# Will this change to a Trainium2 kernel pass its check?

The kernel runs 3 model parts in a row (aimv2, helium, llama1b) on the 8 cores of one Trainium2 chip. It is written with Tile and Bass and kept as a source tree under src/, which a build step joins into one file. The check builds it, runs it in the instruction-level simulator with the race detector on, and compares the outputs with a reference. The source before the change passes.

## The change

~~~diff
--- a/src/order.py
+++ b/src/order.py
@@ -1,5 +1,5 @@
 ORDER = [
-    ("columns", 0), ("load", 23, False), ("columns", 1), ("a.residual",), ("zero", 0), ("zero", 1), ("zero", 2),
+    ("columns", 0), ("load", 8, False), ("columns", 1), ("load", 11, False), ("a.residual",), ("zero", 0), ("zero", 1), ("zero", 2),
     ("warm", 8, 7), ("g.turn", 0), ("a.squares", 0), ("a.squares", 1), ("a.squares", 2), ("a.squares", 3),
     ("warm", 2, 7), ("a.root", 0), ("a.scale", 0), ("a.root", 1), ("a.turn", 0), ("warm", 7, 7), ("a.scale", 1),
     ("a.root", 2), ("a.scale", 2), ("a.turn", 1), ("warm", 1, 7), ("a.root", 3), ("a.scale", 3), ("a.turn", 2),
@@ -9,7 +9,7 @@
     ("a.turn_p", 2, "dve"), ("a.scores", 0), ("a.mix", 2), ("a.norm", 3), ("a.turn_p", 3, "act"), ("a.norm", 0),
     ("a.mix", 3), ("a.turn_p", 0, "dve"), ("a.mix", 0), ("g.turn", 1), ("consts",), ("h.fold", 0), ("h.fold", 1),
     ("h.fold", 2), ("warm", 14, 3), ("core",), ("a.project", 1), ("a.sums_x1", 1), ("a.project", 3), ("a.project", 2),
-    ("a.sums_x1", 3), ("a.sums_x1", 2), ("h.fold", 3), ("h.fold", 4), ("h.fold", 5), ("a.gate", 1), ("load", 1),
+    ("a.sums_x1", 3), ("a.sums_x1", 2), ("h.fold", 3), ("h.fold", 4), ("h.fold", 5), ("a.gate", 1), ("load", 4), ("load", 1),
     ("load", 1), ("a.root_x1", 1), ("a.up", 1), ("load", 1), ("a.activate", 1), ("a.root_x1", 2), ("a.finish", 1),
     ("h.fold", 6), ("load", 3), ("load", 1), ("a.gate", 2), ("load", 1), ("a.root_x1", 3), ("a.up", 2), ("load", 1),
     ("a.activate", 2), ("a.turn_hid", 1), ("a.gate", 3), ("a.finish", 2), ("h.fold", 7), ("a.down", 1),
~~~

## Review

The diff splits the step ("load", 23, False) in src/order.py into 8 and 11, and adds a ("load", 4) before the later loads. Which code in src/ handles the "load" step and its third element, and where is ORDER consumed?

~~~text
$ grep -rnE '"load"|ORDER|def load|\.load\(|loads' src
src/main.py:3:from src.order import ORDER
src/main.py:21:        arena = Arena(tc, stack, BUFFERS, ORDER)
src/main.py:25:        schedule.run(kit, ORDER)
src/common/arena.py:31:def loading(first, end, order):
src/common/arena.py:34:        if step[0] == "load":
src/common/stream.py:10:    def load(self, count, gated=True):
src/common/stream.py:24:        assert next(self.chunks, None) is None, "the order leaves loads out"
src/common/columns.py:13:def load(kit, group):
src/order.py:1:ORDER = [
src/order.py:2:    ("columns", 0), ("load", 23, False), ("columns", 1), ("a.residual",), ("zero", 0), ("zero", 1), ("zero", 2),
src/order.py:12:    ("a.sums_x1", 3), ("a.sums_x1", 2), ("h.fold", 3), ("h.fold", 4), ("h.fold", 5), ("a.gate", 1), ("load", 1),
src/order.py:13:    ("load", 1), ("a.root_x1", 1), ("a.up", 1), ("load", 1), ("a.activate", 1), ("a.root_x1", 2), ("a.finish", 1),
src/order.py:14:    ("h.fold", 6), ("load", 3), ("load", 1), ("a.gate", 2), ("load", 1), ("a.root_x1", 3), ("a.up", 2), ("load", 1),
src/order.py:20:    ("a.sums_y", 3), ("load", 3), ("h.multiply", 0), ("h.root", 1), ("h.rotate", 0), ("h.multiply", 1), ("load", 3),
src/order.py:21:    ("h.turn", 0), ("a.rows", 3, "act"), ("h.rotate", 1), ("h.scores", 0, 1), ("h.scores", 0, 0), ("load", 1),
src/order.py:23:    ("h.turn_p", 0, 0, "dve"), ("h.scores", 1, 0), ("load", 1), ("l.turn_keys", 4, "dve"), ("h.mix", 0),
src/order.py:26:    ("h.norm", 1, 1), ("h.turn_p", 1, 0, "dve"), ("load", 1), ("a.turn_hid", 0), ("load", 2), ("h.scores", 2, 0),
src/order.py:27:    ("h.project", 0), ("h.norm", 2, 0), ("load", 1), ("h.turn_p", 1, 1, "act"), ("l.prepare",), ("h.scores", 2, 1),
src/order.py:30:    ("l.turn_keys", 7, "act"), ("load", 1), ("l.spread",), ("a.fold", 0), ("h.send_mix", 2), ("l.score",),
src/order.py:31:    ("l.softmax",), ("h.project", 1), ("load", 1), ("l.turn",), ("h.write", 0), ("l.own",), ("h.send", 1), ("l.mix",),
src/steps.py:5:from src.aimv2 import loads as a_loads
src/steps.py:14:from src.helium import loads as h_loads
src/steps.py:18:from src.llama1b import loads as l_loads
src/steps.py:24:    a_loads.tokens,
src/steps.py:25:    a_loads.projections,
src/steps.py:26:    a_loads.output,
src/steps.py:27:    a_loads.hidden,
src/steps.py:28:    h_loads.projections,
src/steps.py:29:    h_loads.output,
src/steps.py:30:    l_loads.keys,
src/steps.py:31:    l_loads.projections,
src/steps.py:32:    l_loads.values,
src/steps.py:33:    l_loads.output,
src/steps.py:36:    "load": lambda kit, *args: kit.stream.load(*args),
src/steps.py:44:    "a.residual": a_loads.residual,
src/chunks.py:13:def loads(name):
src/build.py:158:def load(name):
src/llama1b/plan.py:1:from src.chunks import loads
src/llama1b/plan.py:11:    Buffer("l.w_q", (2, SLOTS // 4, HEADS * E), BF16, loads("l.projections"), "l.multiply", 4, shared=True),
src/llama1b/plan.py:12:    Buffer("l.w_v", (2, SLOTS, E), BF16, loads("l.projections"), "l.multiply"),
(50 lines in all)
~~~

The step "load" calls kit.stream.load in src/common/stream.py, and the arena in src/common/arena.py also reads ORDER in a function named loading. What do the stream's count and gated argument do to each chunk's transfer, queue and wait?

~~~text
$ cat -n src/common/stream.py | sed -n '1,60p'
1	from src.common.order import wait_for
2	RING = 8
3	FIRST = 8
4	SHORT = 512
5	class Stream:
6	    def __init__(self, kit, lists):
7	        self.kit, self.issued = kit, 0
8	        self.ring = [kit.tc.alloc_semaphore(f"stream{i}") for i in range(RING)]
9	        self.chunks = (chunk for each in lists for chunk in each(kit))
10	    def load(self, count, gated=True):
11	        tc, nc = self.kit.tc, self.kit.nc
12	        for _ in range(count):
13	            chunk = next(self.chunks)
14	            landed = self.ring[self.issued % RING]
15	            cap = {} if self.issued < FIRST else {"max_dma_last_dim": SHORT}
16	            self.issued += 1
17	            done = {(landed, 16 * len(chunk)): [self.kit.arena.tile_of(chunk[0][0])[:]]}
18	            with tc.tile_critical(name=f"load{self.issued}", done=done) as section:
19	                for out, in_ in chunk:
20	                    nc.sync.dma_start(out, in_, **cap).then_inc(landed, 16)
21	            if gated and self.kit.last_matmul is not None:
22	                wait_for(tc, section, self.kit.last_matmul)
23	    def finish(self):
24	        assert next(self.chunks, None) is None, "the order leaves loads out"
~~~

The grep named loading in src/common/arena.py line 31 as a reader of the "load" steps. How does the arena turn chunk positions into lifetimes and offsets, and does it know of the gated argument?

~~~text
$ cat -n src/common/arena.py | sed -n '1,80p'
1	from typing import NamedTuple
2	from src.common.dims import BANK, P, PSUM, SIZE
3	LIMIT = 190 * 1024
4	START, END = "start", "end"
5	class Buffer(NamedTuple):
6	    name: str
7	    shape: tuple
8	    dtype: object
9	    born: str
10	    dies: str
11	    count: int = 1
12	    rows: int = P
13	    shared: bool = False
14	    @property
15	    def bytes(self):
16	        n = SIZE[self.dtype]
17	        for d in self.shape:
18	            n *= d
19	        return -(-n // 32) * 32
20	    def life(self, index, order):
21	        def places(steps):
22	            if steps in (START, END):
23	                return [-1 if steps == START else len(order)]
24	            if steps.startswith("load:"):
25	                return loading(*map(int, steps.split(":")[1:]), order)
26	            every = self.count == 1 or self.shared
27	            mine = [i for i, s in enumerate(order) if s[0] in steps.split() and (every or s[1] == index)]
28	            assert mine, f"{self.name}: no step {steps} {index}"
29	            return mine
30	        return min(places(self.born)), max(places(self.dies))
31	def loading(first, end, order):
32	    places, done = [], 0
33	    for i, step in enumerate(order):
34	        if step[0] == "load":
35	            if done < end and done + step[1] > first:
36	                places.append(i)
37	            done += step[1]
38	    return places
39	def lay_out(buffers, order):
40	    placed, offsets = [], {}
41	    todo = [(b, i, *b.life(i, order)) for b in buffers for i in range(b.count)]
42	    todo.sort(key=lambda x: (x[2] - x[3], -x[0].bytes))
43	    for b, i, lo, hi in todo:
44	        assert lo <= hi, (b.name, i)
45	        start = 0
46	        for s, e in sorted((s, e) for s, e, l, h in placed if l <= hi and lo <= h):
47	            if start + b.bytes <= s:
48	                break
49	            start = max(start, e)
50	        placed.append((start, start + b.bytes, lo, hi))
51	        offsets[b.name, i] = start
52	    return offsets, max(e for _, e, _, _ in placed)
53	class Arena:
54	    def __init__(self, tc, stack, buffers, order):
55	        names = [b.name for b in buffers]
56	        assert len(set(names)) == len(names), "two buffers share a name"
57	        self.buffers = {b.name: b for b in buffers}
58	        self.offsets, top = lay_out(buffers, order)
59	        assert top <= LIMIT, f"the plan needs {top} bytes of SBUF"
60	        self.sbuf = stack.enter_context(tc.tile_pool(name="arena", bufs=1))
61	        self.psum = stack.enter_context(tc.tile_pool(name="banks", bufs=1, space=PSUM))
62	        self.tiles, self.turn = {}, {}
63	    def __call__(self, name, index=0):
64	        if (name, index) not in self.tiles:
65	            b = self.buffers[name]
66	            assert index < b.count, (name, index)
67	            label = name.replace(".", "_") + f"_{index}"
68	            self.tiles[name, index] = self.sbuf.tile([b.rows, *b.shape], b.dtype, name=label, offset=self.offsets[name, index])
69	        return self.tiles[name, index]
70	    def all_of(self, name):
71	        return [self(name, i) for i in range(self.buffers[name].count)]
72	    def tile_of(self, view):
73	        return next(t for t in self.tiles.values() if t[:].tensor.name == view.tensor.name)
74	    def bank(self, ring, shape, dtype):
75	        turn = self.turn[ring] = self.turn.get(ring, -1) + 1
76	        index = ring[turn % len(ring)]
77	        return self.psum.tile(list(shape), dtype, name=f"bank{index}", offset=index * BANK)
~~~

The grep showed loads(name) at src/chunks.py line 13, called by src/llama1b/plan.py. Which chunks stand at positions 0 to 30, so that the ones moved by the diff can be named?

~~~text
$ cat -n src/chunks.py | sed -n '1,40p'
1	CHUNKS = (
2	    ("a.tokens", 4),
3	    ("a.projections", 3),
4	    ("a.output", 1),
5	    ("a.hidden", 7),
6	    ("h.projections", 9),
7	    ("h.output", 4),
8	    ("l.keys", 4),
9	    ("l.projections", 6),
10	    ("l.values", 4),
11	    ("l.output", 4),
12	)
13	def loads(name):
14	    at = 0
15	    for other, n in CHUNKS:
16	        if other == name:
17	            return f"load:{at}:{at + n}"
18	        at += n
19	    raise KeyError(name)
~~~

src/chunks.py puts h.projections at 4+3+1+7=15 up to 24, so 8+11=19 now ends the ungated loads inside it: chunks 19 to 22 move behind h.fold 5. Which slices do these four chunks write?

~~~text
$ cat -n src/helium/loads.py | sed -n '1,40p'
1	import concourse.bass as bass
2	from src.common.dims import P, cols
3	from src.helium.config import KD, KO, Y
4	def halves(kit, buffer, name, pieces, slots):
5	    w = kit.ins[name][:, :].rearrange("(m p k) c -> p m (k c)", p=P, m=2)
6	    n = slots // pieces * kit.ins[name].shape[1]
7	    for i in range(pieces):
8	        tile = kit.arena(buffer, i)[:].rearrange("p m k c -> p m (k c)")
9	        yield [(tile[:, m], w[:, m, i * n : (i + 1) * n]) for m in range(2)]
10	def projections(kit):
11	    for buffer, name, pieces in (("h.q_raw", "helium_w_q", 4), ("h.k_raw", "helium_w_k", 2), ("h.v_raw", "helium_w_v", 2)):
12	        yield from halves(kit, buffer, name, pieces, KD)
13	    names = ("helium_cos", "helium_sin")
14	    yield [(kit.arena("h.angles")[:, i], kit.ins[n][:, :].rearrange("(t p) e -> p t e", p=P)) for i, n in enumerate(names)]
15	def output(kit):
16	    w = [kit.ins["helium_w_o"][:, bass.ds(kit.core * P + half * Y, P)].rearrange("(k p) c -> p k c", p=P) for half in range(2)]
17	    for i in range(4):
18	        yield [(kit.arena("h.w_o", i)[:, :, half, :], w[half][:, cols(i, KO // 4), :]) for half in range(2)]
~~~

The diff leaves h.fold 0 to 5 ahead of the new ("load", 4), whose chunks 19 to 22 are h.projections. Which file holds the body of h.fold, and which lines use the fold weights?

~~~text
$ grep -rnE 'h\.fold|h_fold|"h\.w|def fold' src
src/aimv2/fold.py:6:def fold(kit, t):
src/order.py:10:    ("a.mix", 3), ("a.turn_p", 0, "dve"), ("a.mix", 0), ("g.turn", 1), ("consts",), ("h.fold", 0), ("h.fold", 1),
src/order.py:11:    ("h.fold", 2), ("warm", 14, 3), ("core",), ("a.project", 1), ("a.sums_x1", 1), ("a.project", 3), ("a.project", 2),
src/order.py:12:    ("a.sums_x1", 3), ("a.sums_x1", 2), ("h.fold", 3), ("h.fold", 4), ("h.fold", 5), ("a.gate", 1), ("load", 1),
src/order.py:14:    ("h.fold", 6), ("load", 3), ("load", 1), ("a.gate", 2), ("load", 1), ("a.root_x1", 3), ("a.up", 2), ("load", 1),
src/order.py:15:    ("a.activate", 2), ("a.turn_hid", 1), ("a.gate", 3), ("a.finish", 2), ("h.fold", 7), ("a.down", 1),
src/order.py:31:    ("l.softmax",), ("h.project", 1), ("load", 1), ("l.turn",), ("h.write", 0), ("l.own",), ("h.send", 1), ("l.mix",),
src/order.py:32:    ("h.project", 2), ("h.send", 2), ("h.write", 1), ("h.write", 2), ("l.project",), ("a.rows", 0, "act"),
src/steps.py:13:from src.helium import fold as h_fold
src/steps.py:67:    "h.fold": h_fold.fold_halves,
src/steps.py:79:    "h.write": h_out.write,
src/llama1b/qkv.py:17:        accumulate(kit, bank[:, m, :], [own] + [(arena("h.w_o", k // n)[:, k % n, m, :], few[:, k, :]) for k in range(KO)])
src/helium/plan.py:12:    Buffer("h.q_raw", (2, KD // 4, HEADS * E), BF16, loads("h.projections"), "h.fold", 4, shared=True),
src/helium/plan.py:13:    Buffer("h.k_raw", (2, KD // 2, E), BF16, loads("h.projections"), "h.fold", 2, shared=True),
src/helium/plan.py:14:    Buffer("h.v_raw", (2, KD // 2, E), BF16, loads("h.projections"), "h.fold", 2, shared=True),
src/helium/plan.py:15:    Buffer("h.w", (KD, QKV), BF16, "h.fold", "h.multiply"),
src/helium/plan.py:16:    Buffer("h.w_part", (QKV,), F32, "h.fold", "h.fold", 2, shared=True),
src/helium/plan.py:17:    Buffer("h.w_o", (KO // 4, 2, P), BF16, loads("h.output"), "h.project l.collect", 4, shared=True),
src/helium/fold.py:4:def fold_halves(kit, k):
src/helium/fold.py:5:    w, second, g = kit.arena("h.w"), kit.arena("h.w_part", k % 2), kit.arena("g.helium_g_a")
src/helium/outproj.py:12:    pairs += [(mix[:, k // HEADS, k % HEADS, :], arena("h.w_o", k // n)[:, k % n, :, :]) for k in range(KO)]
src/helium/loads.py:18:        yield [(kit.arena("h.w_o", i)[:, :, half, :], w[half][:, cols(i, KO // 4), :]) for half in range(2)]
src/helium/qkv.py:11:    y, w = kit.arena("a.y_all", source(i)), kit.arena("h.w")
~~~

The first grep gave src/aimv2/loads.py as the source of chunks 0 to 14, with a.residual in the same file. How many transfers does each chunk hold, and on which queue does a.residual issue now that 11 loads come after columns 1?

~~~text
$ cat -n src/aimv2/loads.py | sed -n '1,50p'
1	import concourse.bass as bass
2	from src.aimv2.config import HC, KD, KH, TILES, rows_of
3	from src.common.dims import P, cols
4	def tall(w):
5	    return w[:, :].rearrange("(k p) c -> p k c", p=P)
6	def spread(w):
7	    return w[:, :].rearrange("(p k) c -> p k c", p=P)
8	def tokens(kit):
9	    for t in range(TILES):
10	        yield [(kit.arena("a.x", t)[:], kit.ins["aimv2_x"][cols(t), :])]
11	def projections(kit):
12	    for i, name in ((1, "aimv2_w_k"), (0, "aimv2_w_q"), (2, "aimv2_w_v")):
13	        yield [(kit.arena("a.w_qkv", i)[:], tall(kit.ins[name]))]
14	def output(kit):
15	    yield [(kit.arena("a.w_o")[:], spread(kit.ins["aimv2_w_o"]))]
16	def residual(kit):
17	    core = kit.nc.gpsimd.partition_id()
18	    x = kit.ins["aimv2_x"][:, bass.ds(core * P, P)].rearrange("(t p) c -> p t c", p=P)
19	    kit.nc.gpsimd.dma_start(kit.arena("a.xr")[:], x)
20	def hidden(kit):
21	    for buffer, name in (("a.w_g", "aimv2_w_gate"), ("a.w_u", "aimv2_w_up")):
22	        for half in range(2):
23	            rows = spread(kit.ins[name])[:, cols(half, KD // 2), :]
24	            yield [(kit.arena(buffer, half)[:].rearrange("p k c -> p (k c)"), rows.rearrange("p k c -> p (k c)"))]
25	    for f in range(KH):
26	        rows = kit.ins["aimv2_w_down"][f * P : min(HC, (f + 1) * P), :]
27	        yield [(kit.arena("a.w_d", f)[: rows_of(f), :], rows)]
~~~

src/helium/loads.py gives chunks 15 to 18 to h.q_raw, 19 and 20 to h.k_raw, 21 and 22 to h.v_raw, and 23 to h.angles. Does fold_halves, run for k = 0 to 5 before ("load", 4), read h.k_raw and h.v_raw?

~~~text
$ cat -n src/helium/fold.py | sed -n '1,40p'
1	from src.common.dims import ACT, ALU
2	from src.helium.config import E, HEADS, KD
3	PARTS = (("h.q_raw", 4, 0, HEADS * E), ("h.k_raw", 2, HEADS * E, E), ("h.v_raw", 2, HEADS * E + E, E))
4	def fold_halves(kit, k):
5	    w, second, g = kit.arena("h.w"), kit.arena("h.w_part", k % 2), kit.arena("g.helium_g_a")
6	    for name, pieces, at, n in PARTS:
7	        raw, part = kit.arena(name, k * pieces // KD)[:, 1, k % (KD // pieces), :], second[:, at : at + n]
8	        kit.nc.scalar.activation(part, raw, ACT.Copy, scale=g[:, 1, k : k + 1])
9	    for name, pieces, at, n in PARTS:
10	        first, part = kit.arena(name, k * pieces // KD)[:, 0, k % (KD // pieces), :], second[:, at : at + n]
11	        kit.nc.vector.scalar_tensor_tensor(w[:, k, at : at + n], first, g[:, 0, k : k + 1], part, ALU.mult, ALU.add)
~~~

fold_halves answers yes: lines 6 to 11 read h.k_raw and h.v_raw for each k, so h.fold 0 precedes their loads in program order. Does the library raise an error when building a read of a tile that has no earlier writer, or does the simulator report it?

~~~text
$ grep -rnE '[Uu]ninit|[Uu]nwritten|before (it is |being )?writ|never (been )?written|no writer|read.before|not (been )?written|without.*writ' lib/concourse
(library or docs, not printed)
~~~

src/helium/fold.py lines 6 to 11 read h.k_raw and h.v_raw at each k, while ("load", 4) writes them later in ORDER. What do the documents say of a tile read that precedes its write?

~~~text
$ grep -rnE '[Uu]ninit|[Uu]nwritten|never (been )?written|no writer|read before|not (been )?written|before.*written|NaN|nan' docs
(library or docs, not printed)
~~~

The greps pointed to check_uninitialized_reads in lib/concourse/bass_interp_rust.pyi line 453 and timeline_sim.py line 176, but did not show a build refusal. Does the Tile library speak of rejecting a tile that is read with no write?

~~~text
$ grep -rnE 'uninitialized.read|uninitialized_read|read.*(no|any|first|without).*(write|writer)|[Rr]ead.*(stale|garbage)' lib/concourse/tile.py
(nothing)
~~~

The earlier docs grep pointed to docs/trainium-docs/programming-models/02-tile.md line 63, on tiles that share bytes, and did not settle a read with no earlier write. What does that page say of deadlock, program order, raised errors and reads?

~~~text
$ grep -rnE 'program order|deadlock|raise|refus|uninit|reads? (of )?a tile|is read' docs/trainium-docs/programming-models/02-tile.md
(library or docs, not printed)
~~~

The grep of lib/concourse/tile.py printed no refusal, and the matches in the Tile page did not settle the matter, so a refusal at build stays open but unlikely. Does the check report a bad read, given that h.fold 0 to 5 read h.k_raw and h.v_raw before ("load", 4)?

## Verdict

1. The diff replaces 23 early chunks with 8 + 11 = 19, and places ("load", 4) after h.fold 5. src/common/stream.py lines 12-13 take chunks in sequence, so chunks 19 to 22 move.
2. By src/chunks.py, h.projections starts at 4+3+1+7=15. By src/helium/loads.py lines 11-14, chunks 15-18 fill h.q_raw, 19-20 h.k_raw, 21-22 h.v_raw, and 23 h.angles.
3. src/helium/fold.py lines 6-11 read h.q_raw, h.k_raw and h.v_raw at every k. Before, all 23 chunks preceded h.fold 0 in ORDER, so the reads had an earlier writer. Now h.fold 0 to 5 have none for h.k_raw and h.v_raw, and the load likely waits for these reads.
4. Memory: src/common/arena.py lines 31-38 count all load steps that meet chunks 15 to 23, so h.k_raw is placed from ("load", 11) on. That reserves the bytes but fills nothing; they are unwritten or hold an older tensor.
5. Semaphores: the chunk sequence and ring index (stream.py line 14) are unchanged; the waits on a reused semaphore were not read, so this stays open with low weight.
6. Queue: the four chunks are now gated on the last matmul (lines 21-22). No wait from that matmul back to them was read; a deadlock stays open with low weight.
7. The read before the write weighs most. A refusal at build was not found; the simulator likely reports the bad read.

Forecast: bad read.

## The check

~~~text
tile_stack_aimv2_helium_llama1b.py: 47 modules, 1281 lines
E   concourse.bass_interp.WorkerFailure: Worker process crashed during simulation: 1 (exit code 1), 2 (exit code 1), 3 (exit code 1), 4 (exit code 1), 5 (exit code 1), 6 (exit code 1), 7 (exit code 1), 8 (exit code 1)
E   Worker 1 raised RuntimeError: Attempt to read data for sbuf tensor h_k_raw_0_612 (id: 109) accessed memory that's uninitialized [len(self.mem_ids) = 244]
E   caused by RuntimeError: in instruction I-613: OpDebugInfo(OpDebugInfoData { op_name: None, tensorizer_id: None, filename: Some("tile_stack_aimv2_helium_llama1b.py"), lineno: Some(791), bass_funcname: Some("helium_fold__fold_halves"), kernel_name: Some("test_tile_stack_aimv2_helium_llama1b:timed_kernel"), 
E   (The other workers' errors are in this exception's `raised`, and on stderr.)
1 failed
~~~

## Finding the cause

The check answered yes: worker 1 read h_k_raw_0 uninitialized at I-613 in fold_halves. In program order the first reader of that tile is h.fold 0 in src/order.py. Which whole lines hold the new ("load", 4) and the steps just ahead of h.fold 0?

~~~text
$ cat -n src/order.py | sed -n '1,20p'
1	ORDER = [
2	    ("columns", 0), ("load", 8, False), ("columns", 1), ("load", 11, False), ("a.residual",), ("zero", 0), ("zero", 1), ("zero", 2),
3	    ("warm", 8, 7), ("g.turn", 0), ("a.squares", 0), ("a.squares", 1), ("a.squares", 2), ("a.squares", 3),
4	    ("warm", 2, 7), ("a.root", 0), ("a.scale", 0), ("a.root", 1), ("a.turn", 0), ("warm", 7, 7), ("a.scale", 1),
5	    ("a.root", 2), ("a.scale", 2), ("a.turn", 1), ("warm", 1, 7), ("a.root", 3), ("a.scale", 3), ("a.turn", 2),
6	    ("warm", 2, 7), ("a.turn", 3), ("warm", 2, 7), ("a.query_key", 1, 0), ("a.query_key", 0, 0),
7	    ("a.query_key", 1, 1), ("a.scores", 1), ("a.query_key", 0, 1), ("a.values", 0), ("a.norm", 1), ("a.values", 1),
8	    ("a.turn_p", 1, "dve"), ("a.scores", 2), ("zero", 3), ("open",), ("a.mix", 1), ("a.scores", 3), ("a.norm", 2),
9	    ("a.turn_p", 2, "dve"), ("a.scores", 0), ("a.mix", 2), ("a.norm", 3), ("a.turn_p", 3, "act"), ("a.norm", 0),
10	    ("a.mix", 3), ("a.turn_p", 0, "dve"), ("a.mix", 0), ("g.turn", 1), ("consts",), ("h.fold", 0), ("h.fold", 1),
11	    ("h.fold", 2), ("warm", 14, 3), ("core",), ("a.project", 1), ("a.sums_x1", 1), ("a.project", 3), ("a.project", 2),
12	    ("a.sums_x1", 3), ("a.sums_x1", 2), ("h.fold", 3), ("h.fold", 4), ("h.fold", 5), ("a.gate", 1), ("load", 4), ("load", 1),
13	    ("load", 1), ("a.root_x1", 1), ("a.up", 1), ("load", 1), ("a.activate", 1), ("a.root_x1", 2), ("a.finish", 1),
14	    ("h.fold", 6), ("load", 3), ("load", 1), ("a.gate", 2), ("load", 1), ("a.root_x1", 3), ("a.up", 2), ("load", 1),
15	    ("a.activate", 2), ("a.turn_hid", 1), ("a.gate", 3), ("a.finish", 2), ("h.fold", 7), ("a.down", 1),
16	    ("a.turn_hid", 2), ("a.up", 3), ("a.activate", 3), ("a.finish", 3), ("a.down", 2), ("a.turn_hid", 3),
17	    ("l.turn_keys", 1, "dve"), ("a.down", 3), ("a.fold", 1), ("l.turn_keys", 0, "dve"), ("l.turn_keys", 5, "act"),
18	    ("a.sums_y", 1), ("a.project", 0), ("l.turn_keys", 6, "act"), ("a.fold", 2), ("a.sums_x1", 0), ("a.sums_y", 2),
19	    ("l.turn_keys", 2, "dve"), ("l.turn_keys", 3, "act"), ("a.fold", 3), ("h.root", 0), ("a.rows", 1, "act"),
20	    ("a.sums_y", 3), ("load", 3), ("h.multiply", 0), ("h.root", 1), ("h.rotate", 0), ("h.multiply", 1), ("load", 3),
~~~

The check named h_k_raw_0, whose load would move ahead of h.fold 0 while src/common/stream.py line 21 gates it on kit.last_matmul. Which lines set last_matmul, and what does wait_for do with it?

~~~text
$ grep -rnE 'last_matmul|def wait_for|add_manual_dep' src
src/common/transpose.py:4:        kit.last_matmul = kit.nc.tensor.transpose(bank[: block.free_size(), i, :rows], block, kit.const.eye[:rows, :rows])
src/common/kit.py:15:    last_matmul: object = None
src/common/stream.py:21:            if gated and self.kit.last_matmul is not None:
src/common/stream.py:22:                wait_for(tc, section, self.kit.last_matmul)
src/common/order.py:6:def wait_for(tc, section, earlier):
src/common/order.py:9:    tc.add_manual_dep(section, name, why, reason="queue policy")
src/common/matmul.py:4:        kit.last_matmul = kit.nc.tensor.matmul(out, lhsT, rhs, start=first and i == 0, stop=last and i == len(pairs) - 1)
src/common/pipeline.py:23:                kit.last_matmul.then_inc(sems["pe"], 1)
src/common/pipeline.py:37:        kit.last_matmul = section
~~~

The lines showed ("load", 4) on line 12 behind h.fold 0 to 5, and last_matmul set by matmul, transpose and a pipeline section; of the body of wait_for they showed only line 9, a call of tc.add_manual_dep. Does the check pass with ("load", 4) on line 7, ahead of the folds and still gated?

The message names h_k_raw_0, read uninitialized in fold_halves. src/common/stream.py line 13 takes chunks in sequence, and src/chunks.py puts h.projections at 15 to 23. The change cuts the early loads to 8 + 11 = 19, so chunks 19 and 20 (h.k_raw) and 21 and 22 (h.v_raw) are issued by ("load", 4) on line 12 of src/order.py. h.fold 0 on line 10 comes first, and src/helium/fold.py lines 6 to 11 read both buffers for each k. No writer precedes those reads in program order, so the fold has no earlier load of these two buffers to wait for and reads bytes that no load of them has written. Cutting the early loads to 19 and leaving the other four to ("load", 4) behind h.fold 5 set it off. Placed on line 7, it keeps the four chunks later than the first 19 and ahead of each fold.

~~~diff
--- a/src/order.py
+++ b/src/order.py
@@ -4,12 +4,12 @@
     ("warm", 2, 7), ("a.root", 0), ("a.scale", 0), ("a.root", 1), ("a.turn", 0), ("warm", 7, 7), ("a.scale", 1),
     ("a.root", 2), ("a.scale", 2), ("a.turn", 1), ("warm", 1, 7), ("a.root", 3), ("a.scale", 3), ("a.turn", 2),
     ("warm", 2, 7), ("a.turn", 3), ("warm", 2, 7), ("a.query_key", 1, 0), ("a.query_key", 0, 0),
-    ("a.query_key", 1, 1), ("a.scores", 1), ("a.query_key", 0, 1), ("a.values", 0), ("a.norm", 1), ("a.values", 1),
+    ("load", 4), ("a.query_key", 1, 1), ("a.scores", 1), ("a.query_key", 0, 1), ("a.values", 0), ("a.norm", 1), ("a.values", 1),
     ("a.turn_p", 1, "dve"), ("a.scores", 2), ("zero", 3), ("open",), ("a.mix", 1), ("a.scores", 3), ("a.norm", 2),
     ("a.turn_p", 2, "dve"), ("a.scores", 0), ("a.mix", 2), ("a.norm", 3), ("a.turn_p", 3, "act"), ("a.norm", 0),
     ("a.mix", 3), ("a.turn_p", 0, "dve"), ("a.mix", 0), ("g.turn", 1), ("consts",), ("h.fold", 0), ("h.fold", 1),
     ("h.fold", 2), ("warm", 14, 3), ("core",), ("a.project", 1), ("a.sums_x1", 1), ("a.project", 3), ("a.project", 2),
-    ("a.sums_x1", 3), ("a.sums_x1", 2), ("h.fold", 3), ("h.fold", 4), ("h.fold", 5), ("a.gate", 1), ("load", 4), ("load", 1),
+    ("a.sums_x1", 3), ("a.sums_x1", 2), ("h.fold", 3), ("h.fold", 4), ("h.fold", 5), ("a.gate", 1), ("load", 1),
     ("load", 1), ("a.root_x1", 1), ("a.up", 1), ("load", 1), ("a.activate", 1), ("a.root_x1", 2), ("a.finish", 1),
     ("h.fold", 6), ("load", 3), ("load", 1), ("a.gate", 2), ("load", 1), ("a.root_x1", 3), ("a.up", 2), ("load", 1),
     ("a.activate", 2), ("a.turn_hid", 1), ("a.gate", 3), ("a.finish", 2), ("h.fold", 7), ("a.down", 1),
~~~

The check likely passes: chunks 19 to 22 are written before h.fold 0 in program order, the chunk sequence and the total of 8 + 11 + 4 = 23 ahead of the next load stay the same, and the buffers are reserved from the load of 11.

~~~text
tile_stack_aimv2_helium_llama1b.py: 47 modules, 1281 lines
Relative error of output 0 in the simulator: 3.845e-03
Relative error of output 1 in the simulator: 5.928e-03
Relative error of output 2 in the simulator: 7.244e-03
1 passed
~~~

The fix was run again with one part left out at a time (lines of the changed kernel):
- src/order.py:7: needed; without it: E   ValueError: min() iterable argument is empty
- src/order.py:12: needed; without it: E   StopIteration

## Why

src/common/stream.py line 13 takes chunks in sequence, so cutting the early loads in src/order.py from 23 to 8 + 11 = 19 left chunks 19 to 22 to ("load", 4), behind h.fold 5. By src/helium/loads.py these fill h.k_raw and h.v_raw, which src/helium/fold.py reads from h.fold 0 on. The check stopped in fold_halves at an uninitialized read of h_k_raw_0. With ("load", 4) on line 7, ahead of h.fold 0 and still gated, it passed. The runs do not isolate h.v_raw, which moved together with h.k_raw.

To carry away: the source before the change and the version that passed put the loads of h.k_raw and h.v_raw ahead of h.fold 0 in ORDER; the version that failed put them behind h.fold 5.

Read before the verdict: src/common/stream.py:1-60, src/common/arena.py:1-80, src/chunks.py:1-40, src/helium/loads.py:1-40, src/aimv2/loads.py:1-50, src/helium/fold.py:1-40.
